# Will this change to a Trainium2 kernel pass its check?

The kernel runs 3 model parts in a row (opt, t5dec, granited) on the 8 cores of one Trainium2 chip. It is written with Tile and Bass and kept as a source tree under src/, which a build step joins into one file. The check builds it, runs it in the instruction-level simulator with the race detector on, and compares the outputs with a reference. The source before the change passes.

## The change

~~~diff
--- a/src/t5dec/cross_attn.py
+++ b/src/t5dec/cross_attn.py
@@ -34,8 +34,8 @@
     k.dve.reciprocal(k.total[h][:], k.total[h][:])
     divide_rows(engine, k.prob[h][:], k.total[h][:])
 def cross_transpose(k, h, banks):
-    for half, bank in enumerate(banks):
-        ps = k.bank(bank[0], [P, 4, P], BF16, bank[1])
+    for half, (name, number) in enumerate(banks):
+        ps = k.bank(name, [P, 4, P], BF16, number)
         blocks = range(4 * half, 4 * half + 4)
         turn(k.nc, ps, [k.prob[h][:, b * P : (b + 1) * P] for b in blocks], k.const.ident)
         evacuate(k.nc, "act" if half else "dve", k.prob_t[h][:, 4 * half : 4 * half + 4, :], ps[:])
--- a/src/t5dec/cross_out.py
+++ b/src/t5dec/cross_out.py
@@ -10,7 +10,7 @@
         pairs = [(cols[:, 2 * r + pair, c, :], mix(r)) for r in range(N_CORES)]
         chain(k.nc, ps[c][:], pairs, opens=pair == 0, closes=pair == 1)
 def cross_residual_gain(k):
-    k.x2_gain = k.early.at(12288, "t5dec.x2_gain", [P, 2, T], F32)
+    k.x2_gain = k.stage_tile("x2_gain", [P, 2, T], F32)
     for c in range(2):
         k.dve.tensor_scalar(out=k.x2_gain[:, c, :], in0=k.x2[:, c, :], scalar1=k.gain_m[:, c : c + 1], scalar2=None, op0=ALU.mult)
 def cross_output(k, half, ps, meanwhile):
--- a/src/t5dec/ffn.py
+++ b/src/t5dec/ffn.py
@@ -32,9 +32,9 @@
         chain(k.nc, k.gu[i][:, n, tok], pairs, opens=half != 1 and n == 0, skip_group_check=True)
 def ffn_gate(k, i):
     scale = k.r_m[:].rearrange("p h t -> p (h t)").unsqueeze(1).to_broadcast([P, 2, T])
-    gu = k.early.at(1024 * i, f"t5dec.gu{i}", [P, 2, T], F32)
+    gu = k.stage_tile(f"gu{i}", [P, 2, T], F32)
     k.dve.tensor_tensor(out=gu[:], in0=k.gu[i][:], in1=scale, op=ALU.mult)
-    act = k.early.at(8192 + 512 * i, f"t5dec.act{i}", [P, T], F32)
+    act = k.stage_tile(f"act{i}", [P, T], F32)
     k.act.activation(act[:], gu[:, 0, :], ACTF.Gelu_apprx_tanh)
     k.gated[i] = act, gu
 def ffn_product(k, i):
@@ -44,7 +44,7 @@
     k.ex.gather(f"hid{i}", (k.hid_g[i][:], hid[:]))
 def ffn_last_tile(k, i, banks):
     ps = [k.bank(name, [P, T], number=number) for name, number in banks]
-    gelu = k.early.at(1024 * i, "t5dec.gelu_last", [P, 2, T], F32)
+    gelu = k.stage_tile(f"gu{i}", [P, 2, T], F32)
     hid = k.tile(f"hid{i}", [P, T], BF16)
     r_m = k.r_m[:].rearrange("p h t -> p (h t)")
     for n, name in enumerate(("w_g", "w_u")):
--- a/src/t5dec/input.py
+++ b/src/t5dec/input.py
@@ -14,7 +14,7 @@
     k.x_own = k.tile("x_own", [P, OWN], BF16)
     k.dve.tensor_copy(k.x_own[:], handed.own(k.rank(k.dve)))
 def input_norm(k):
-    junk = k.early.at(4096, "t5dec.junk", [P, D], BF16)
+    junk = k.stage_tile("junk", [P, D], BF16)
     ssq, tmp = k.tile("ssq_a", [P, 2], F32), k.tile("tmp_a", [P, 4], F32)
     for h in range(2):
         half = slice(1024 * h, 1024 * h + 1024)
@@ -50,7 +50,7 @@
     k.dve.tensor_copy(gains[:].rearrange("p (n c) -> p c n", n=2), ps[:])
     k.gain_c, k.gain_m = gains[:, 0:2], gains[:, 2:4]
 def input_transpose(k):
-    k.h_t = k.early.at(12288, "t5dec.h_t", [P, KT, T], BF16)
+    k.h_t = k.stage_tile("h_t", [P, KT, T], BF16)
     for half in range(2):
         ps, tiles = k.bank("turn", [P, 8, P], BF16, half), slice(8 * half, 8 * half + 8)
         turn(k.nc, ps, [k.handed.tile(8 * half + j) for j in range(8)], k.const.ident)
--- a/src/t5dec/layer.py
+++ b/src/t5dec/layer.py
@@ -1,5 +1,5 @@
-from src.common.names import GELU, P, SQRT
-from src.t5dec.config import TH
+from src.common.names import BF16, GELU, P, SQRT
+from src.t5dec.config import CH, S, TH
 from src.t5dec.cross_attn import (
     cross_exp, cross_mix_a, cross_mix_b, cross_normalise, cross_query, cross_scores, cross_transpose,
 )
@@ -43,7 +43,9 @@
     values_pipeline(k, (1, 2, 3, 4))
     cross_query(k)
     k.stream.until("t5dec.w_dn")
-    k.place_attention()
+    k.prob = [k.stage_tile(f"prob{h}", [P, S], BF16) for h in range(4)]
+    k.prob_t = [k.stage_tile(f"prob_t{h}", [P, CH, P], BF16) for h in range(4)]
+    k.scores, k.total = [], []
     cross_scores(k, 0)
     cross_exp(k, 0)
     cross_exp(k, 1)
--- a/src/t5dec/mem_kv.py
+++ b/src/t5dec/mem_kv.py
@@ -12,11 +12,11 @@
     def evacuation():
         evacuate(k.nc, engine, k.mem_t[:, c, 8 * half : 8 * half + 8, :], ps[:])
     return lambda: (transposes(), evacuation()), transposes, evacuation
-def unit_keys(k, chunks, pair, bank, engine):
+def unit_keys(k, chunks, pair, name, engine):
     ps, first, n = [], chunks[0], len(chunks)
     def part(half):
         if half == 0:
-            ps.append(k.bank(bank[0], [P, n, P], number=bank[1]))
+            ps.append(k.bank(name, [P, n, P], number=pair))
         w, cols = k.weight(f"w_ck{half}"), slice(pair * P, (pair + 1) * P)
         pairs = [(w[:, j, cols], k.mem_t[:, first : first + n, 8 * half + j, :]) for j in range(8)]
         chain(k.nc, ps[0][:], pairs, opens=half == 0, closes=half == 1)
@@ -51,6 +51,6 @@
     for chunks in ((0,), (1,), (2,), (3,), (4, 5), (6, 7)):
         for pair, which in enumerate("ab"):
             name = "K" + "".join(map(str, chunks)) + which
-            bank = ("chain" if chunks == (1,) else "fill"), pair
+            bank = "chain" if chunks == (1,) else "fill"
             k.units[name], k.units[f"{name}0"], k.units[f"{name}1"] = unit_keys(k, chunks, pair, bank, "act")
 
--- a/src/t5dec/plan.py
+++ b/src/t5dec/plan.py
@@ -5,6 +5,11 @@
 from src.t5dec import config
 from src.t5dec.config import CH, FT, S, T, TH, W
 from src.t5dec.loads import MARKS, Loads
+EARLY = {
+    "junk": 4, "s_self": 8, "p_self": 10, "pt_self": 11, "h_t": 12,
+    **{f"prob{h}": 2 * h for h in range(4)}, **{f"prob_t{h}": 8 + 2 * h for h in range(4)}, "x2_gain": 12,
+    **{f"gu{i}": i for i in range(5)}, **{f"act{i}": 8 + i / 2 for i in range(4)},
+}
 class T5dec(Layer):
     ARRIVALS = config.ARRIVALS
     def __init__(self, program, ins, out):
@@ -35,10 +40,8 @@
         self.mem_t = self.area("mem_t").tile("t5dec.mem_t", [P, CH, KT, P], BF16)
         self.qk_t = tile("qk_t", [P, 4, T], BF16)
         self.x2, self.x3 = (tile(name, [P, 2, T], F32) for name in ("x2", "x3"))
-    def place_attention(self):
-        self.prob = [self.early.at(2 * KIB * h, f"t5dec.prob{h}", [P, S], BF16) for h in range(4)]
-        self.prob_t = [self.early.at(8 * KIB + 2 * KIB * h, f"t5dec.prob_t{h}", [P, 8, P], BF16) for h in range(4)]
-        self.scores, self.total = [], []
+    def stage_tile(self, name, shape, dtype):
+        return self.early.at(int(EARLY[name] * KIB), f"t5dec.{name}", shape, dtype)
     def weight(self, name):
         return self.stream[f"t5dec.{name}"]
     def by_parity(self, name, j):
--- a/src/t5dec/self_attn.py
+++ b/src/t5dec/self_attn.py
@@ -26,8 +26,8 @@
     pe_fence(k.nc, ps[0][:], ps[1][:], k.qk_t[:])
     for pair in range(2):
         pair_scores(k.nc, [ps[i][:, pair, :] for i in range(2)], k.qk_t[:, pair, :], k.qk_t[:, 2 + pair, :])
-    s = k.early.at(8192, "t5dec.s_self", [P, 4, P], F32)
-    k.p_self = k.early.at(10240, "t5dec.p_self", [P, 4, P], BF16)
+    s = k.stage_tile("s_self", [P, 4, P], F32)
+    k.p_self = k.stage_tile("p_self", [P, 4, P], BF16)
     neg, total = (k.tile(name, [P, 4], F32) for name in ("neg_self", "l_self"))
     causal = k.const.causal.unsqueeze(1).to_broadcast([P, 2, P])
     for i in range(2):
@@ -43,7 +43,7 @@
 def self_transpose(k):
     pt = k.bank("chain", [P, 4, P], BF16, 2)
     turn(k.nc, pt, [k.p_self[:, n, :] for n in range(4)], k.const.ident)
-    k.pt_self = k.early.at(11264, "t5dec.pt_self", [P, 4, P], BF16)
+    k.pt_self = k.stage_tile("pt_self", [P, 4, P], BF16)
     k.dve.tensor_copy(k.pt_self[:], pt[:])
 def self_mix(k):
     mix = k.bank("chain", [P, 2 * T], number=3)
~~~

## Review

The diff reroutes every k.early.at placement through stage_tile and a module-level table EARLY. The offsets in the removed and added lines look equal, so the questions are who else uses early, EARLY, stage_tile, place_attention, KIB or the name gelu_last anywhere in src/, and where the area and its at method are defined.

~~~text
$ grep -rnE '\bearly\b|EARLY|stage_tile|place_attention|gelu_last|KIB =|KIB,|def at\b|def area\b|def bank\b|prob_t|k\.scores|k\.total' src
src/schedule.py:26:        opt_stages.prefetch(opt, t5dec.loads.early())
src/common/layer.py:29:    def area(self, name):
src/common/layer.py:37:    def bank(self, banks, shape, dtype=F32, number=None):
src/common/arena.py:4:KIB = 1024
src/common/arena.py:17:        "mem_t": (100, 132), "early": (132, 148), "state": (148, 202.6875), "vectors": (204, TOP / KIB),
src/common/arena.py:42:    def at(self, offset, name, shape, dtype):
src/common/arena.py:54:    def area(self, layer, name):
src/common/arena.py:61:    def bank(self, layer, banks, shape, dtype=F32, number=None):
src/t5dec/cross_attn.py:27:    k.scores += ps
src/t5dec/cross_attn.py:30:    row_max(k.nc, neg[:], k.scores[h][:], k.r_c[:])
src/t5dec/cross_attn.py:31:    exp_rows(k.nc, k.prob[h][:], k.scores[h][:], neg[:], total[:], k.r_c[:])
src/t5dec/cross_attn.py:32:    k.total.append(total)
src/t5dec/cross_attn.py:34:    k.dve.reciprocal(k.total[h][:], k.total[h][:])
src/t5dec/cross_attn.py:35:    divide_rows(engine, k.prob[h][:], k.total[h][:])
src/t5dec/cross_attn.py:41:        evacuate(k.nc, "act" if half else "dve", k.prob_t[h][:, 4 * half : 4 * half + 4, :], ps[:])
src/t5dec/cross_attn.py:44:    pe_fence(k.nc, ps[:], k.v[:], k.prob_t[2 * pair][:], k.prob_t[2 * pair + 1][:])
src/t5dec/cross_attn.py:46:    blocks = [(values[:, b], [k.prob_t[2 * pair + i][:, b, tok] for i in range(2)]) for b in range(CH)]
src/t5dec/layer.py:46:    k.place_attention()
src/t5dec/plan.py:13:        self.early = self.area("early")
src/t5dec/plan.py:38:    def place_attention(self):
src/t5dec/plan.py:39:        self.prob = [self.early.at(2 * KIB * h, f"t5dec.prob{h}", [P, S], BF16) for h in range(4)]
src/t5dec/plan.py:40:        self.prob_t = [self.early.at(8 * KIB + 2 * KIB * h, f"t5dec.prob_t{h}", [P, 8, P], BF16) for h in range(4)]
src/t5dec/self_attn.py:29:    s = k.early.at(8192, "t5dec.s_self", [P, 4, P], F32)
src/t5dec/self_attn.py:30:    k.p_self = k.early.at(10240, "t5dec.p_self", [P, 4, P], BF16)
src/t5dec/self_attn.py:46:    k.pt_self = k.early.at(11264, "t5dec.pt_self", [P, 4, P], BF16)
src/t5dec/cross_out.py:13:    k.x2_gain = k.early.at(12288, "t5dec.x2_gain", [P, 2, T], F32)
src/t5dec/ffn.py:35:    gu = k.early.at(1024 * i, f"t5dec.gu{i}", [P, 2, T], F32)
src/t5dec/ffn.py:37:    act = k.early.at(8192 + 512 * i, f"t5dec.act{i}", [P, T], F32)
src/t5dec/ffn.py:47:    gelu = k.early.at(1024 * i, "t5dec.gelu_last", [P, 2, T], F32)
src/t5dec/loads.py:38:    def early(self):
src/t5dec/input.py:17:    junk = k.early.at(4096, "t5dec.junk", [P, D], BF16)
src/t5dec/input.py:53:    k.h_t = k.early.at(12288, "t5dec.h_t", [P, KT, T], BF16)
~~~

The grep lists every k.early.at placement and shows that no other file in src/ holds EARLY or stage_tile. It points to src/common/arena.py, where at stands on line 42, area on 54, and the early range 132 to 148 on line 17. Does at order a new tile behind older overlapping ones by offset, by name or by creation order, and do names have to be unique?

~~~text
$ cat -n src/common/arena.py | sed -n '1,80p'
1	from math import prod
2	from concourse import mybir
3	from src.common.names import F32, PSUM
4	KIB = 1024
5	BANK = 2048
6	UNIT = 32
7	DMA_UNIT = 256
8	TOP = 212_608
9	AREAS = {
10	    "program": {"const": (0, 4)},
11	    "opt": {
12	        "w2": (4, 36), "w3": (36, 68), "w0": (68, 100), "w1": (100, 132),
13	        "state": (132, 204),
14	    },
15	    "t5dec": {
16	        "weights": (4, 100),
17	        "mem_t": (100, 132), "early": (132, 148), "state": (148, 202.6875), "vectors": (204, TOP / KIB),
18	    },
19	    "granited": {
20	        "weights": (4, 156),
21	        "state": (156, 200.5), "consts": (202.6875, TOP / KIB),
22	        "first_x": (200.5, 202.6875), "gate": (200.5, 202.6875),
23	    },
24	}
25	BANKS = {
26	    "opt": {"acc": (0, 5), "s": (5, 2), "t": (7, 1)},
27	    "t5dec": {"turn": (0, 2), "fill": (2, 2), "chain": (4, 4)},
28	    "granited": {"chain": (0, 4), "keys": (4, 4)},
29	}
30	def size_of(shape, dtype):
31	    return prod(shape[1:]) * mybir.dt.size(dtype)
32	class Area:
33	    def __init__(self, arena, name, start, end):
34	        self.arena, self.name, self.start, self.next, self.end = arena, name, start, start, end
35	    def take(self, size, align=UNIT):
36	        first = -(-self.next // align) * align
37	        self.next = first + -(-size // UNIT) * UNIT
38	        assert self.next <= self.end, f"area {self.name} is {self.next - self.end} bytes too small"
39	        return first
40	    def tile(self, name, shape, dtype, align=UNIT):
41	        return self.arena.place(name, shape, dtype, self.take(size_of(shape, dtype), align))
42	    def at(self, offset, name, shape, dtype):
43	        assert self.start + offset + size_of(shape, dtype) <= self.end, f"{name} reaches beyond {self.name}"
44	        return self.arena.place(name, shape, dtype, self.start + offset)
45	    def ring(self, name, shape, dtype, turns, align=UNIT):
46	        size = -(-size_of(shape, dtype) // align) * align
47	        first = self.take(size * turns, align)
48	        return lambda: self.arena.place(name, shape, dtype, first, turns)
49	class Arena:
50	    def __init__(self, tc, enter):
51	        self.sbuf = enter(tc.sbuf_pool(name="arena", bufs=1))
52	        self.psum = enter(tc.tile_pool(name="banks", bufs=1, space=PSUM))
53	        self.count = 0
54	    def area(self, layer, name):
55	        return Area(self, f"{layer}.{name}", *(int(kib * KIB) for kib in AREAS[layer][name]))
56	    def place(self, name, shape, dtype, offset, turns=1):
57	        self.count += 1
58	        align = DMA_UNIT if offset % DMA_UNIT == 0 else None
59	        tag = f"{name}.ring" if turns > 1 else f"{name}.{self.count}"
60	        return self.sbuf.tile(shape, dtype, name=f"{name}.{self.count}", tag=tag, bufs=turns, offset=offset, align_bytes=align)
61	    def bank(self, layer, banks, shape, dtype=F32, number=None):
62	        self.count += 1
63	        (first, turns), name = BANKS[layer][banks], f"{layer}.{banks}"
64	        if number is not None:
65	            assert 0 <= number < turns, f"{name} has no bank {number}"
66	            first, turns = first + number, 1
67	        tag = f"{name}.ring" if turns > 1 else f"{name}.{self.count}"
68	        return self.psum.tile(shape, dtype, name=f"{name}.{self.count}", tag=tag, bufs=turns, offset=BANK * first)
~~~

Line 44 of arena.py places a tile by byte offset alone and lines 57 to 60 number every name, so a reused name such as gu4 cannot collide there. The diff adds BF16, CH and S to the imports of src/t5dec/layer.py and the module global EARLY to src/t5dec/plan.py, and src/build.py joins modules into one file. How does the join treat imports and equal top-level names such as S or CH?

~~~text
$ cat -n src/build.py | sed -n '1,75p'
1	"""Joins the modules under src/ into the graded kernel file: python src/build.py [output file].
2	
3	The modules import each other as usual, by full path: "from src.common.arena import place", "from src.common import arena".
4	The walk starts at src/main.py. In the joined file each module's top-level names get the module's path as a prefix, so two
5	modules may use the same name. Not supported: "import *", imports of src modules inside a function, look-ups of a
6	module's names by string (globals(), getattr on a module), assignments to another module's names.
7	"""
8	import ast
9	import json
10	import sys
11	from pathlib import Path
12	
13	SRC = Path(__file__).resolve().parent
14	NAME = (SRC / "NAME").read_text().strip()
15	FUNCS = (ast.FunctionDef, ast.AsyncFunctionDef, ast.Lambda)
16	COMPS = (ast.ListComp, ast.SetComp, ast.DictComp, ast.GeneratorExp)
17	
18	
19	def path_of(module):
20	    return SRC.parent / (module.replace(".", "/") + ".py")
21	
22	
23	def bound(nodes):
24	    """Names that these statements bind in their own scope."""
25	    out, todo = set(), list(nodes)
26	    while todo:
27	        n = todo.pop()
28	        if isinstance(n, (ast.FunctionDef, ast.AsyncFunctionDef, ast.ClassDef)):
29	            out.add(n.name)
30	        elif isinstance(n, (ast.Import, ast.ImportFrom)):
31	            out |= {(a.asname or a.name).split(".")[0] for a in n.names}
32	        elif isinstance(n, COMPS):
33	            todo += [x for x in ast.walk(n) if isinstance(x, ast.NamedExpr)]
34	        elif not isinstance(n, ast.Lambda):
35	            if isinstance(n, ast.Name) and not isinstance(n.ctx, ast.Load):
36	                out.add(n.id)
37	            if isinstance(n, (ast.ExceptHandler, ast.MatchAs, ast.MatchStar)) and n.name:
38	                out.add(n.name)
39	            todo += ast.iter_child_nodes(n)
40	    return out
41	
42	
43	class Module:
44	    def __init__(self, name):
45	        self.name, self.text = name, path_of(name).read_text()
46	        self.tree = ast.parse(self.text, str(path_of(name)))
47	        self.prefix = "" if name == "src.main" else name.removeprefix("src.").replace(".", "_") + "__"
48	        self.names, self.modules, self.drop, self.edits, self.strong, self.futures = {}, {}, [], [], set(), []
49	        for n in ast.walk(self.tree):
50	            ours = isinstance(n, ast.ImportFrom) and (n.level or (n.module or "").split(".")[0] == "src")
51	            ours = ours or isinstance(n, ast.Import) and any(a.name.split(".")[0] == "src" for a in n.names)
52	            if ours and (n not in self.tree.body or getattr(n, "level", 0)):
53	                sys.exit(f"{path_of(name)}:{n.lineno}: import src modules at the top of the file, by full path")
54	            if ours:
55	                self.drop.append(n)
56	                for a in n.names:
57	                    if isinstance(n, ast.Import):
58	                        if not a.asname:
59	                            sys.exit(f"{path_of(name)}:{n.lineno}: write 'import {a.name} as x'")
60	                        self.modules[a.asname] = a.name
61	                    elif path_of(f"{n.module}.{a.name}").exists():
62	                        self.modules[a.asname or a.name] = f"{n.module}.{a.name}"
63	                    else:
64	                        self.names[a.asname or a.name] = (n.module, a.name, n.lineno)
65	            elif isinstance(n, ast.ImportFrom) and n.module == "__future__":
66	                self.drop.append(n)
67	        self.own = bound(n for n in self.tree.body if n not in self.drop)
68	        self.imports = list(dict.fromkeys([m for m, _, _ in self.names.values()] + list(self.modules.values())))
69	
70	    def resolve(self, name, at):
71	        if name in self.own:
72	            return self.name, self.prefix + name
73	        if name not in self.names:
74	            sys.exit(f"{at}: {self.name} has no name {name}")
75	        module, there, line = self.names[name]
~~~

The first grep showed place_attention called on line 46 of src/t5dec/layer.py, and the diff unfolds that call in place with S, CH and BF16 imported. What order do the stages that place early tiles run in, and what stands between one placement and the next around that line?

~~~text
$ cat -n src/t5dec/layer.py | sed -n '1,80p'
1	from src.common.names import GELU, P, SQRT
2	from src.t5dec.config import TH
3	from src.t5dec.cross_attn import (
4	    cross_exp, cross_mix_a, cross_mix_b, cross_normalise, cross_query, cross_scores, cross_transpose,
5	)
6	from src.t5dec.cross_out import cross_output, cross_output_part, cross_residual_gain
7	from src.t5dec.ffn import ffn_down, ffn_factor, ffn_factor_rows, ffn_gate, ffn_last_tile, ffn_product, ffn_tile
8	from src.t5dec.input import (
9	    input_gain, input_norm, input_norm_row, input_transpose, own_gains, own_residual, take_x,
10	)
11	from src.t5dec.mem_kv import mem_kv_units, values_pipeline
12	from src.t5dec.self_attn import project_qk, project_v, self_mix, self_output, self_scores, self_transpose
13	def begin(k, handed):
14	    k.place_tiles()
15	    mem_kv_units(k)
16	    take_x(k, handed)
17	def self_attention(k):
18	    k.fill("T0a T0b T1a T1b T2a T2b T3a T3b K0a K0b K1a K1b")
19	    input_gain(k)
20	    input_transpose(k)
21	    input_norm(k)
22	    project_qk(k, 0, "w_q")
23	    input_norm_row(k)
24	    own_residual(k)
25	    own_gains(k)
26	    k.fill("K2a K2b")
27	    project_qk(k, 1, "w_k")
28	    project_v(k)
29	    k.fill("K3a")
30	    self_scores(k)
31	    k.fill("K3b T4a T4b")
32	    self_transpose(k)
33	    k.fill("T5a-")
34	    self_mix(k)
35	    k.fill("T5a+ T5b T6a T6b K45a K45b")
36	    k.stream.until("t5dec.w_g")
37	    k.fill("T7a T7b K67a K67b")
38	    self_output(k, "V0a")
39	    k.stream.until("t5dec.w_u")
40	    k.fill("V0b")
41	def cross_attention(k):
42	    k.dve.memset(k.y_g[:, 1:, :], 0.0)
43	    values_pipeline(k, (1, 2, 3, 4))
44	    cross_query(k)
45	    k.stream.until("t5dec.w_dn")
46	    k.place_attention()
47	    cross_scores(k, 0)
48	    cross_exp(k, 0)
49	    cross_exp(k, 1)
50	    k.fill("V5a V5b V6a")
51	    cross_scores(k, 1)
52	    cross_normalise(k, 0, k.pool)
53	    cross_exp(k, 2)
54	    cross_normalise(k, 1, k.pool)
55	    cross_exp(k, 3)
56	    cross_normalise(k, 2, k.dve)
57	    cross_normalise(k, 3, k.dve)
58	    k.fill("V6b V7a V7b")
59	    turn, chain = ([(name, n) for n in range(4)] for name in ("turn", "chain"))
60	    cross_transpose(k, 0, turn[:2])
61	    cross_transpose(k, 1, chain[:2])
62	    cross_transpose(k, 2, chain[2:])
63	    cross_mix_a(k, 0, 0)
64	    cross_transpose(k, 3, turn[:2])
65	    cross_mix_b(k, 0, 1)
66	    cross_mix_a(k, 1, 0)
67	    cross_mix_b(k, 1, 1)
68	    cross_residual_gain(k)
69	    k.act.preload_act_table_set(SQRT)
70	    co = [[k.bank(name, [P, TH], number=n) for name, n in banks] for banks in ((chain[0], chain[3]), (chain[1], turn[1]))]
71	    cross_output_part(k, co[0], 0, 0)
72	    cross_output_part(k, co[0], 0, 1)
73	    cross_output(k, 0, co[0], lambda: cross_output_part(k, co[1], 1, 0))
74	    cross_output_part(k, co[1], 1, 1)
75	    cross_output(k, 1, co[1], lambda: None)
76	def feed_forward(k):
77	    k.gu, k.gated = {}, {}
78	    ffn_factor(k)
79	    k.act.preload_act_table_set(GELU)
80	    for half in range(2):
~~~

Lines 43 to 75 of src/t5dec/layer.py show the cross_attention stages in order and the unfolded lines would sit exactly at line 46; build.py line 4 says each module's top-level names get the module's path as a prefix. Lines 76 to 80 open feed_forward, which calls ffn_gate and ffn_last_tile from the diff. Which values of i reach ffn_gate and ffn_last_tile, so that the EARLY keys gu0 to gu4 and act0 to act3 suffice?

~~~text
$ cat -n src/t5dec/layer.py | sed -n '76,115p'
76	def feed_forward(k):
77	    k.gu, k.gated = {}, {}
78	    ffn_factor(k)
79	    k.act.preload_act_table_set(GELU)
80	    for half in range(2):
81	        for i in range(2):
82	            ffn_tile(k, i, ("fill", i), half)
83	    ffn_factor_rows(k, 3)
84	    ffn_gate(k, 0)
85	    ffn_gate(k, 1)
86	    ffn_product(k, 0)
87	    ffn_product(k, 1)
88	    for i in (2, 3):
89	        ffn_tile(k, i, ("chain", i - 2))
90	        ffn_gate(k, i)
91	        ffn_product(k, i)
92	    ffn_last_tile(k, 4, (("chain", 2), ("turn", 0)))
93	    ffn_down(k)
~~~

Lines 80 to 92 of src/t5dec/layer.py pass 0 to 3 to ffn_gate and 4 to ffn_last_tile, so gu0 to gu4 and act0 to act3 cover the keys, and gu4 lands on 4 KiB like gelu_last before. The diff puts EARLY and stage_tile into src/t5dec/plan.py. Does plan.py hold KIB and the layer's tile order there, and is the class free of another stage_tile?

~~~text
$ cat -n src/t5dec/plan.py | sed -n '1,60p'
1	from src.common.arena import KIB
2	from src.common.exchange import Landings
3	from src.common.layer import Layer
4	from src.common.names import BF16, F32, KT, N_CORES, P, U16
5	from src.t5dec import config
6	from src.t5dec.config import CH, FT, S, T, TH, W
7	from src.t5dec.loads import MARKS, Loads
8	class T5dec(Layer):
9	    ARRIVALS = config.ARRIVALS
10	    def __init__(self, program, ins, out):
11	        super().__init__(program, "t5dec", ins, out)
12	        self.loads = Loads(self)
13	        self.early = self.area("early")
14	        self.units, self.sq = {}, []
15	        self.stream.expect(*MARKS)
16	        self.stream.add(self.loads.late())
17	        vectors = self.area("vectors")
18	        self.g_a_rows = vectors.tile("t5dec.g_a_rows", [2, 1024], BF16)
19	        self.own_gain_rows = vectors.tile("t5dec.own_gain_rows", [2, W], BF16)
20	    def place_tiles(self):
21	        tile = self.tile
22	        self.landings = Landings(self)
23	        landing = self.landings.place
24	        self.mix_g = landing("mix_g", [P, N_CORES, 2 * T])
25	        self.x2_land = landing("x2_g", [P, N_CORES, 2 * T + 4], U16)
26	        self.x2_g = self.x2_land[:].bitcast(BF16)
27	        self.cmix_a = [landing(f"cmix_a{h}", [P, N_CORES, TH]) for h in range(2)]
28	        self.cmix_b = landing("cmix_b", [P, N_CORES, 2 * TH])
29	        self.kt = tile("kt", [P, 2, S], BF16)
30	        self.y_g = landing("y_g", [P, N_CORES, W])
31	        self.v = tile("v", [P, CH, W], BF16)
32	        self.x3_land = landing("x3_g", [P, 2, N_CORES, 2 * TH + 4], U16)
33	        self.x3_g = self.x3_land[:].bitcast(BF16)
34	        self.hid_g = [landing(f"hid_g{i}", [P, N_CORES, T]) for i in range(FT)]
35	        self.mem_t = self.area("mem_t").tile("t5dec.mem_t", [P, CH, KT, P], BF16)
36	        self.qk_t = tile("qk_t", [P, 4, T], BF16)
37	        self.x2, self.x3 = (tile(name, [P, 2, T], F32) for name in ("x2", "x3"))
38	    def place_attention(self):
39	        self.prob = [self.early.at(2 * KIB * h, f"t5dec.prob{h}", [P, S], BF16) for h in range(4)]
40	        self.prob_t = [self.early.at(8 * KIB + 2 * KIB * h, f"t5dec.prob_t{h}", [P, 8, P], BF16) for h in range(4)]
41	        self.scores, self.total = [], []
42	    def weight(self, name):
43	        return self.stream[f"t5dec.{name}"]
44	    def by_parity(self, name, j):
45	        slot, c = divmod(j, 2)
46	        return self.weight(f"{name}{slot % 2}")[:, slot // 2 * 2 + c, :]
47	    def fill(self, tokens):
48	        for token in tokens.split():
49	            self.units.pop(token)()
50	def feature_tiles(x):
51	    return x.rearrange("t (h q s) -> t h s q", h=2, s=8)
~~~

plan.py line 1 imports KIB, and lines 8 to 51 hold no other stage_tile; lines 39 and 40 give the old offsets and the literal 8 where the new line says CH. The diff also unpacks bank pairs in cross_transpose and passes unit_keys a bank name with pair as its number. Are CH 8 and S 1024 in the config, and who calls these two functions with which arguments?

~~~text
$ grep -rnE '^(CH|S|T|TH|FT|D|W|OWN|KT|P|BF16|KIB)\b.*=|^[A-Z, 0-9_]+ = |unit_keys|cross_transpose|\.units\[|p_self|pt_self|x2_gain|h_t\b' src/t5dec
src/t5dec/cross_attn.py:36:def cross_transpose(k, h, banks):
src/t5dec/config.py:2:T = 128
src/t5dec/config.py:3:TH = T // 2
src/t5dec/config.py:4:S = 1024
src/t5dec/config.py:5:CH = S // 128
src/t5dec/config.py:6:W = 256
src/t5dec/config.py:7:FF = 640
src/t5dec/config.py:8:FT = FF // 128
src/t5dec/config.py:9:EPS = 1e-6
src/t5dec/config.py:10:SCALE = 0.125
src/t5dec/config.py:11:ARRIVALS = 14
src/t5dec/layer.py:4:    cross_exp, cross_mix_a, cross_mix_b, cross_normalise, cross_query, cross_scores, cross_transpose,
src/t5dec/layer.py:60:    cross_transpose(k, 0, turn[:2])
src/t5dec/layer.py:61:    cross_transpose(k, 1, chain[:2])
src/t5dec/layer.py:62:    cross_transpose(k, 2, chain[2:])
src/t5dec/layer.py:64:    cross_transpose(k, 3, turn[:2])
src/t5dec/plan.py:9:    ARRIVALS = config.ARRIVALS
src/t5dec/self_attn.py:12:        chain(k.nc, ps[:, cols], [(k.by_parity(name, j)[:, cols], k.h_t[:, j, :]) for j in range(KT)])
src/t5dec/self_attn.py:21:    chain(k.nc, ps[:], [(k.h_t[:, j, :], k.by_parity("w_v", j)) for j in range(KT)])
src/t5dec/self_attn.py:30:    k.p_self = k.early.at(10240, "t5dec.p_self", [P, 4, P], BF16)
src/t5dec/self_attn.py:39:            exp_rows(k.nc, k.p_self[:, n, :], s[:, n, :], neg[:, n : n + 1], total[:, n : n + 1], k.sc_a[:])
src/t5dec/self_attn.py:42:        divide_rows(k.dve, k.p_self[:, n, :], total[:, n : n + 1])
src/t5dec/self_attn.py:45:    turn(k.nc, pt, [k.p_self[:, n, :] for n in range(4)], k.const.ident)
src/t5dec/self_attn.py:46:    k.pt_self = k.early.at(11264, "t5dec.pt_self", [P, 4, P], BF16)
src/t5dec/self_attn.py:47:    k.dve.tensor_copy(k.pt_self[:], pt[:])
src/t5dec/self_attn.py:50:    pe_fence(k.nc, mix[:], k.pt_self[:], k.v_self[:])
src/t5dec/self_attn.py:53:        pair_mix(k.nc, mix[:, cols], [(k.v_self[:, cols], [k.pt_self[:, 2 * i + pair, :] for i in range(2)])])
src/t5dec/cross_out.py:13:    k.x2_gain = k.early.at(12288, "t5dec.x2_gain", [P, 2, T], F32)
src/t5dec/cross_out.py:15:        k.dve.tensor_scalar(out=k.x2_gain[:, c, :], in0=k.x2[:, c, :], scalar1=k.gain_m[:, c : c + 1], scalar2=None, op0=ALU.mult)
src/t5dec/cross_out.py:28:    add_scaled(k.nc, outs, [one[:] for one in ps], k.gain_m, [k.x2_gain[:, c, tok] for c in range(2)])
src/t5dec/mem_kv.py:15:def unit_keys(k, chunks, pair, bank, engine):
src/t5dec/mem_kv.py:49:            k.units[name], k.units[f"{name}-"], k.units[f"{name}+"] = unit_transpose(k, c, half, half, engine)
src/t5dec/mem_kv.py:50:        k.units[f"V{c}a"], k.units[f"V{c}b"] = unit_values(k, c, c % 2, "act")
src/t5dec/mem_kv.py:55:            k.units[name], k.units[f"{name}0"], k.units[f"{name}1"] = unit_keys(k, chunks, pair, bank, "act")
src/t5dec/loads.py:5:OFFSET = {
src/t5dec/loads.py:10:MARKS = ("t5dec.mix", "t5dec.x2", "t5dec.x3b", "t5dec.hid4", "t5dec.y")
src/t5dec/loads.py:11:LANES = 7
src/t5dec/input.py:53:    k.h_t = k.early.at(12288, "t5dec.h_t", [P, KT, T], BF16)
src/t5dec/input.py:58:        k.dve.tensor_tensor(out=k.h_t[:, tiles, :], in0=ps[:], in1=gain, op=ALU.mult)
~~~

config.py lines 2 to 8 give T 128, S 1024, CH 8 and FT 5, so the literal 8 and CH agree; layer.py lines 60 to 64 pass two pairs each, and mem_kv.py line 55 is the caller of unit_keys. Does any line of unit_keys still use the removed parameter bank, or does its new parameter name get rebound before part runs?

~~~text
$ cat -n src/t5dec/mem_kv.py | sed -n '1,57p'
1	from src.common.matmul import chain, evacuate, turn
2	from src.common.names import BF16, KT, P
3	from src.t5dec.config import CH, W
4	from src.t5dec.plan import feature_tiles
5	def unit_transpose(k, c, half, bank, engine):
6	    ps = None
7	    def transposes():
8	        nonlocal ps
9	        ps = k.bank("turn", [P, 8, P], BF16, bank)
10	        src = feature_tiles(k.weight(f"mem{c}")[:])
11	        turn(k.nc, ps, [src[:, half, j, :] for j in range(8)], k.const.ident)
12	    def evacuation():
13	        evacuate(k.nc, engine, k.mem_t[:, c, 8 * half : 8 * half + 8, :], ps[:])
14	    return lambda: (transposes(), evacuation()), transposes, evacuation
15	def unit_keys(k, chunks, pair, bank, engine):
16	    ps, first, n = [], chunks[0], len(chunks)
17	    def part(half):
18	        if half == 0:
19	            ps.append(k.bank(bank[0], [P, n, P], number=bank[1]))
20	        w, cols = k.weight(f"w_ck{half}"), slice(pair * P, (pair + 1) * P)
21	        pairs = [(w[:, j, cols], k.mem_t[:, first : first + n, 8 * half + j, :]) for j in range(8)]
22	        chain(k.nc, ps[0][:], pairs, opens=half == 0, closes=half == 1)
23	        if half == 1:
24	            out = k.kt[:, pair, first * P : (first + n) * P].rearrange("p (c t) -> p c t", c=n)
25	            evacuate(k.nc, engine, out, ps[0][:])
26	    return lambda: (part(0), part(1)), lambda: part(0), lambda: part(1)
27	def value_pairs(k, c, tiles):
28	    w = k.weight("w_cv")
29	    return [(k.mem_t[:, c, j, :], w[:, j, :]) for j in tiles]
30	def unit_values(k, c, bank, engine):
31	    ps = None
32	    def first():
33	        nonlocal ps
34	        ps = k.bank("fill", [P, W], number=bank)
35	        chain(k.nc, ps[:], value_pairs(k, c, range(8)), closes=False)
36	    def second():
37	        chain(k.nc, ps[:], value_pairs(k, c, range(8, KT)), opens=False)
38	        evacuate(k.nc, engine, k.v[:, c, :], ps[:])
39	    return first, second
40	def values_pipeline(k, chunks):
41	    banks = [k.bank("fill", [P, W], number=n) for n in range(2)]
42	    fill = lambda c: lambda ps: chain(k.nc, ps[:], value_pairs(k, c, range(KT)))
43	    empty = lambda c: lambda ps: k.act.copy(k.v[:, c, :], ps[:])
44	    k.pipeline.run([(fill(c), k.act, empty(c)) for c in chunks], banks, [k.mem_t, k.weight("w_cv")], [k.v])
45	def mem_kv_units(k):
46	    for c in range(CH):
47	        for half, part in enumerate("ab"):
48	            name, engine = f"T{c}{part}", "dve" if c >= 4 and half == 0 else "act"
49	            k.units[name], k.units[f"{name}-"], k.units[f"{name}+"] = unit_transpose(k, c, half, half, engine)
50	        k.units[f"V{c}a"], k.units[f"V{c}b"] = unit_values(k, c, c % 2, "act")
51	    for chunks in ((0,), (1,), (2,), (3,), (4, 5), (6, 7)):
52	        for pair, which in enumerate("ab"):
53	            name = "K" + "".join(map(str, chunks)) + which
54	            bank = ("chain" if chunks == (1,) else "fill"), pair
55	            k.units[name], k.units[f"{name}0"], k.units[f"{name}1"] = unit_keys(k, chunks, pair, bank, "act")
~~~

unit_keys reads bank on line 19 alone, where the diff puts name and number=pair, and the parameter name is not rebound in part on lines 17 to 25. The first grep pointed to src/common/layer.py lines 29 and 37 for area and bank. Do these pass name, shape, dtype and number through to the arena in the argument order that the diff uses?

~~~text
$ cat -n src/common/layer.py | sed -n '1,60p'
1	from src.common.arena import UNIT, Arena
2	from src.common.consts import Consts
3	from src.common.exchange import Exchange
4	from src.common.names import F32
5	from src.common.pipeline import Pipeline
6	from src.common.stream import Stream
7	class Program:
8	    def __init__(self, tc, enter):
9	        self.tc, self.nc = tc, tc.nc
10	        self.arena, self.stream, self.ex, self.pipeline = Arena(tc, enter), Stream(tc), Exchange(tc), Pipeline(tc)
11	        self.const = Consts(tc.nc, self.arena.area("program", "const"))
12	        self.ranks = {}
13	    def rank(self, engine):
14	        if id(engine) not in self.ranks:
15	            self.ranks[id(engine)] = engine.snap(engine.partition_id())
16	        return self.ranks[id(engine)]
17	class Layer:
18	    ARRIVALS = 0
19	    def __init__(self, program, name, ins, out):
20	        self.name, self.ins, self.out, self.rank = name, ins, out, program.rank
21	        self.tc, self.nc = program.tc, program.nc
22	        self.arena, self.stream, self.ex, self.const = program.arena, program.stream, program.ex, program.const
23	        self.pipeline = program.pipeline
24	        nc = self.nc
25	        self.pe, self.dve, self.act, self.pool, self.sp = nc.tensor, nc.vector, nc.scalar, nc.gpsimd, nc.sync
26	        self.state, self.rings = self.area("state"), {}
27	    def block(self):
28	        return self.ex.block(self.landings, self.ARRIVALS)
29	    def area(self, name):
30	        return self.arena.area(self.name, name)
31	    def tile(self, name, shape, dtype, align=UNIT):
32	        return self.state.tile(f"{self.name}.{name}", shape, dtype, align)
33	    def twice(self, name, shape, dtype, align=UNIT, area=None):
34	        if name not in self.rings:
35	            self.rings[name] = (area or self.state).ring(f"{self.name}.{name}", shape, dtype, 2, align)
36	        return self.rings[name]()
37	    def bank(self, banks, shape, dtype=F32, number=None):
38	        return self.arena.bank(self.name, banks, shape, dtype, number)
~~~

common/layer.py lines 37 and 38 pass banks, shape, dtype and number straight through, so both calls keep their bank. The build docstring spoke of prefixes, and the diff adds a top-level dict with comprehensions and f-strings over h and i and imports S into layer.py. How does build.py rewrite names inside comprehensions, f-strings and function scopes, and would it refuse any of these?

~~~text
$ cat -n src/build.py | sed -n '75,150p'
75	        module, there, line = self.names[name]
76	        return load(module).resolve(there, f"{path_of(self.name)}:{line}")
77	
78	    def edit(self, line, col, old, new):
79	        if new != old:
80	            self.edits.append((line, col, old, new))
81	
82	    def visit(self, n, scopes, top):
83	        """scopes: the local names of the enclosing functions; top: whether n runs when the module is loaded."""
84	        local = lambda name: any(name in s for s in scopes)
85	        at = f"{path_of(self.name)}:{getattr(n, 'lineno', 0)}"
86	        if isinstance(n, ast.Attribute) and isinstance(n.value, ast.Name) and n.value.id in self.modules and not local(n.value.id):
87	            assert isinstance(n.ctx, ast.Load) and n.lineno == n.end_lineno, f"{at}: not supported"
88	            home, new = load(self.modules[n.value.id]).resolve(n.attr, at)
89	            self.edits.append((n.lineno, n.col_offset, n.end_col_offset, new))
90	            top and self.strong.add(home)
91	            return
92	        if isinstance(n, ast.Name):
93	            if not local(n.id) and (n.id in self.own or n.id in self.names):
94	                home, new = self.resolve(n.id, at)
95	                self.edit(n.lineno, n.col_offset, n.id, new)
96	                top and self.strong.add(home)
97	            return
98	        if isinstance(n, (ast.Import, ast.ImportFrom)):
99	            if not scopes and self.prefix:
100	                for a in n.names:
101	                    short = (a.asname or a.name).split(".")[0]
102	                    if a.asname or "." not in a.name:
103	                        self.edits.append((a.lineno, a.col_offset, a.end_col_offset, f"{a.name} as {self.prefix}{short}"))
104	                    else:
105	                        self.edits.append((a.lineno, a.col_offset, a.end_col_offset, f"{a.name}, {short} as {self.prefix}{short}"))
106	            return
107	        if isinstance(n, ast.Global):
108	            self.edits.append((n.lineno, n.col_offset, n.end_col_offset, "global " + ", ".join(self.prefix + x for x in n.names)))
109	            return
110	        if isinstance(n, (ast.FunctionDef, ast.AsyncFunctionDef, ast.ClassDef)) and not local(n.name) and n.name in self.own:
111	            line = self.text.split("\n")[n.lineno - 1].encode()
112	            self.edit(n.lineno, line.index(n.name.encode(), line.index(b"class " if isinstance(n, ast.ClassDef) else b"def ", n.col_offset) + 4), n.name, self.prefix + n.name)
113	        if isinstance(n, FUNCS):
114	            a = n.args
115	            args = [*a.posonlyargs, *a.args, *a.kwonlyargs, *filter(None, (a.vararg, a.kwarg))]
116	            outer = [*a.defaults, *filter(None, a.kw_defaults), *getattr(n, "decorator_list", ())]
117	            outer += [x for x in (*(y.annotation for y in args), getattr(n, "returns", None)) if x]
118	            for x in outer:
119	                self.visit(x, scopes, top)
120	            body = n.body if isinstance(n.body, list) else [n.body]
121	            mine = bound(body) | {x.arg for x in args}
122	            mine -= {g for x in ast.walk(n) if isinstance(x, ast.Global) for g in x.names}
123	            inner = [s for s in scopes if not isinstance(s, frozenset)] + [mine]
124	            for x in body:
125	                self.visit(x, inner, False)
126	        elif isinstance(n, ast.ClassDef):
127	            for x in (*n.bases, *n.keywords, *n.decorator_list):
128	                self.visit(x, scopes, top)
129	            for x in n.body:
130	                self.visit(x, [*scopes, frozenset(bound(n.body))], top)
131	        elif isinstance(n, COMPS):
132	            self.visit(n.generators[0].iter, scopes, top)
133	            mine = {x.id for g in n.generators for x in ast.walk(g.target) if isinstance(x, ast.Name)}
134	            inner = [s for s in scopes if not isinstance(s, frozenset)] + [mine]
135	            for x in ast.iter_child_nodes(n):
136	                if x is n.generators[0]:
137	                    for y in (x.target, *x.ifs):
138	                        self.visit(y, inner, top)
139	                else:
140	                    self.visit(x, inner, top)
141	        else:
142	            for x in ast.iter_child_nodes(n):
143	                self.visit(x, scopes, top)
144	
145	    def joined(self):
146	        lines = [x.encode() for x in self.text.rstrip("\n").split("\n")]
147	        for line, col, old, new in sorted(set(self.edits), reverse=True):
148	            end = old if isinstance(old, int) else col + len(old.encode())
149	            lines[line - 1] = lines[line - 1][:col] + new.encode() + lines[line - 1][end:]
150	        for n in self.drop:
~~~

build.py lines 92 to 97 and 131 to 140 keep comprehension targets such as h and i local and rename EARLY through own names, so the join has no visible reason to refuse. The diff renames gelu_last to gu4 in src/t5dec/ffn.py. Does any line of ffn_last_tile or ffn_gate keep reading a variable or placement that the diff altered, with another shape or reach?

~~~text
$ cat -n src/t5dec/ffn.py | sed -n '20,75p'
20	def ffn_columns(w, j, i):
21	    return w[:, j, 4 * P :] if i == 4 else w[:, j, 2 * P * (i // 2) + i % 2 : 2 * P * (i // 2) + 2 * P : 2]
22	def x3_tile(k, j, half=None):
23	    x = k.x3_g[:, :, j // 2, j % 2 * TH : (j % 2 + 1) * TH]
24	    return x if half is None else x[:, half, :]
25	def ffn_tile(k, i, bank, half=None):
26	    if half in (None, 0):
27	        k.gu[i] = k.bank(bank[0], [P, 2, T], number=bank[1])
28	    tok = slice(0, T) if half is None else slice(TH * half, TH * half + TH)
29	    for n, name in enumerate(("w_g", "w_u")):
30	        w = k.weight(name)
31	        pairs = [(ffn_columns(w, j, i), x3_tile(k, j, half)) for j in range(KT)]
32	        chain(k.nc, k.gu[i][:, n, tok], pairs, opens=half != 1 and n == 0, skip_group_check=True)
33	def ffn_gate(k, i):
34	    scale = k.r_m[:].rearrange("p h t -> p (h t)").unsqueeze(1).to_broadcast([P, 2, T])
35	    gu = k.early.at(1024 * i, f"t5dec.gu{i}", [P, 2, T], F32)
36	    k.dve.tensor_tensor(out=gu[:], in0=k.gu[i][:], in1=scale, op=ALU.mult)
37	    act = k.early.at(8192 + 512 * i, f"t5dec.act{i}", [P, T], F32)
38	    k.act.activation(act[:], gu[:, 0, :], ACTF.Gelu_apprx_tanh)
39	    k.gated[i] = act, gu
40	def ffn_product(k, i):
41	    act, gu = k.gated[i]
42	    hid = k.tile(f"hid{i}", [P, T], BF16)
43	    k.dve.tensor_tensor(out=hid[:], in0=act[:], in1=gu[:, 1, :], op=ALU.mult)
44	    k.ex.gather(f"hid{i}", (k.hid_g[i][:], hid[:]))
45	def ffn_last_tile(k, i, banks):
46	    ps = [k.bank(name, [P, T], number=number) for name, number in banks]
47	    gelu = k.early.at(1024 * i, "t5dec.gelu_last", [P, 2, T], F32)
48	    hid = k.tile(f"hid{i}", [P, T], BF16)
49	    r_m = k.r_m[:].rearrange("p h t -> p (h t)")
50	    for n, name in enumerate(("w_g", "w_u")):
51	        w = k.weight(name)
52	        chain(k.nc, ps[n][:], [(ffn_columns(w, j, i), x3_tile(k, j)) for j in range(KT)])
53	        if n == 0:
54	            k.dve.tensor_tensor(out=gelu[:, 0, :], in0=ps[0][:], in1=r_m, op=ALU.mult)
55	            k.act.activation(gelu[:, 1, :], gelu[:, 0, :], ACTF.Gelu_apprx_tanh)
56	            k.dve.tensor_tensor(out=gelu[:, 0, :], in0=gelu[:, 1, :], in1=r_m, op=ALU.mult)
57	    k.dve.tensor_tensor(out=hid[:], in0=ps[1][:], in1=gelu[:, 0, :], op=ALU.mult)
58	    k.stream.mark(f"t5dec.hid{i}")
59	    k.ex.gather(f"hid{i}", (k.hid_g[i][:], hid[:]))
60	def ffn_down(k):
61	    ps = [k.bank("fill", [P, T], number=c) for c in range(2)]
62	    cols = every_other(k.weight("w_dn")[:])
63	    inner = [(r, c) for r in range(N_CORES) for c in range(2)]
64	    outer = [(r, c) for c in range(2) for r in range(N_CORES)]
65	    for i in range(FT):
66	        for r, c in outer if i == FT - 1 else inner:
67	            k.pe.matmul(
68	                ps[c][:], cols[:, FT * r + i, c, :], k.hid_g[i][:, r, :],
69	                start=i == 0 and r == 0, stop=i == FT - 1 and r == N_CORES - 1,
70	            )
71	    y = k.tile("y", [P, 2, T], BF16)
72	    pt = [k.bank("turn", [P, P], BF16, c) for c in range(2)]
73	    own = k.y_g[:, 0, :].rearrange("t (p c) -> t c p", c=2)
74	    for c in range(2):
75	        k.dve.tensor_tensor(out=y[:, c, :], in0=ps[c][:], in1=k.x3[:, c, :], op=ALU.add)
~~~

ffn.py lines 45 to 59 use gelu through its own variable with shape [P, 2, T], so the placement name and nothing else changes there. arena.py line 60 hands name, tag and offset to the pool's tile method, where a different base name could still matter. Does the Tile library in lib/ sort or match by tile name or tag when it orders overlapping placements?

~~~text
$ grep -rnE 'tag_to|by_tag|sorted\(.*(name|tag)|def sbuf_pool|align_bytes|tag in |name in self' lib/concourse
(library or docs, not printed)
~~~

The last lines showed tag-keyed tables in lib/concourse/tile_autobufs.py, but 89 matches exceed what was printed, so they do not show whether the base name orders anything; that stays open and weighs little, since arena.py lines 57 to 60 give each tile placed by at a tag of its own by a counter. The other hazards are closed on lines read. Does the changed kernel pass the check?

## Verdict

1. The change moves the early offsets from literals into EARLY in KiB, unfolds place_attention at line 46 of layer.py, renames gelu_last to gu4, and unpacks bank pairs.
2. Shared bytes: arena.py line 44 places by offset. junk 4 KiB is 4096, s_self 8 is 8192, p_self 10 is 10240, pt_self 11 is 11264, h_t and x2_gain 12 are 12288. prob is 2h and prob_t is 8 + 2h, as in plan.py lines 39 and 40. gu is i, and act is 8 + i/2, which equals 8192 + 512i bytes. The last tile has i = 4 (layer.py line 92), so gu4 keeps 4096. Shapes stay: CH = 1024 // 128 = 8 (config.py lines 4 and 5).
3. Missing key: layer.py lines 84 to 92 give gates 0 to 3 and last tile 4; the keys cover them.
4. Order and waits: the placements stay at the same points, in the same sequence, with the same readers and writers, so no wait moves.
5. Banks: mem_kv.py lines 54 and 55 passed the name with pair as number; number=pair keeps it. cross_transpose unpacks the same pairs from layer.py lines 59 to 64.
6. Join: build.py lines 92 to 97 and 131 to 140 handle EARLY and its comprehension variables.
7. Open: whether Tile uses base names for ordering was not shown; the counter in arena.py lines 57 to 60 keeps the tags of the early tiles unique, so a failure is unlikely. The heaviest risk, a shifted offset, comes out equal.

Forecast: passes.

## The check

~~~text
tile_stack_opt_t5dec_granited.py: 50 modules, 2453 lines
Relative error of output 0 in the simulator: 5.267e-03
Relative error of output 1 in the simulator: 6.748e-03
Relative error of output 2 in the simulator: 7.742e-03
1 passed
~~~

## What the pass rests on

The check passed with relative errors of 5.267e-03, 6.748e-03 and 7.742e-03; whether base names order anything was not shown by that output. The offsets in EARLY now carry the placement alone, and s_self at 8 and p_self at 10 lie next to each other. Which instructions read s_self and write p_self, and in which order do they stand?

~~~text
$ cat -n src/t5dec/self_attn.py | sed -n '22,56p'
22	    k.v_self = k.tile("v_self", [P, W], BF16)
23	    k.act.activation(k.v_self[:], ps[:], ACTF.Copy, scale=k.r_a[:])
24	def self_scores(k):
25	    ps = [k.bank("chain", [P, 2, P], number=i) for i in range(2)]
26	    pe_fence(k.nc, ps[0][:], ps[1][:], k.qk_t[:])
27	    for pair in range(2):
28	        pair_scores(k.nc, [ps[i][:, pair, :] for i in range(2)], k.qk_t[:, pair, :], k.qk_t[:, 2 + pair, :])
29	    s = k.stage_tile("s_self", [P, 4, P], F32)
30	    k.p_self = k.stage_tile("p_self", [P, 4, P], BF16)
31	    neg, total = (k.tile(name, [P, 4], F32) for name in ("neg_self", "l_self"))
32	    causal = k.const.causal.unsqueeze(1).to_broadcast([P, 2, P])
33	    for i in range(2):
34	        two = slice(2 * i, 2 * i + 2)
35	        k.dve.tensor_tensor(out=s[:, two, :], in0=ps[i][:], in1=causal, op=ALU.subtract)
36	        k.dve.tensor_reduce(out=neg[:, two], in_=s[:, two, :], axis=AXIS.X, op=ALU.max)
37	        scale_max(k.nc, neg[:, two], k.sc_a[:])
38	        for n in (2 * i, 2 * i + 1):
39	            exp_rows(k.nc, k.p_self[:, n, :], s[:, n, :], neg[:, n : n + 1], total[:, n : n + 1], k.sc_a[:])
40	    k.dve.reciprocal(total[:], total[:])
41	    for n in range(4):
42	        divide_rows(k.dve, k.p_self[:, n, :], total[:, n : n + 1])
43	def self_transpose(k):
44	    pt = k.bank("chain", [P, 4, P], BF16, 2)
45	    turn(k.nc, pt, [k.p_self[:, n, :] for n in range(4)], k.const.ident)
46	    k.pt_self = k.stage_tile("pt_self", [P, 4, P], BF16)
47	    k.dve.tensor_copy(k.pt_self[:], pt[:])
48	def self_mix(k):
49	    mix = k.bank("chain", [P, 2 * T], number=3)
50	    pe_fence(k.nc, mix[:], k.pt_self[:], k.v_self[:])
51	    for pair in range(2):
52	        cols = slice(pair * P, (pair + 1) * P)
53	        pair_mix(k.nc, mix[:, cols], [(k.v_self[:, cols], [k.pt_self[:, 2 * i + pair, :] for i in range(2)])])
54	    mix_t = k.tile("mix_t", [P, 2 * T], BF16)
55	    k.dve.tensor_copy(mix_t[:], mix[:])
56	    k.stream.mark("t5dec.mix")
~~~

self_attn.py lines 29 to 39 answer the question: exp_rows reads s and is given p_self as output, and both tiles are placed on lines 29 and 30 before any use. An offset of 8 for p_self would lay it over live bytes of s_self. What do docs/ say Tile does when a tile at a fixed offset overlaps an older one still in use?

~~~text
$ grep -rnE 'overlap|sbuf_pool|offset=' docs
(library or docs, not printed)
~~~

The grep pointed to docs/trainium-docs/programming-models/02-tile.md lines 48 to 65, where overlap of hand-placed tiles is allowed and Tile adds waits at the first write. This read follows from that line. What happens when an older tile is used again, or is still needed by the instruction that first writes the tile over it?

~~~text
$ cat -n docs/trainium-docs/programming-models/02-tile.md | sed -n '44,72p'
(library or docs, not printed)
~~~

The Tile page, lines 48 to 63, showed that a first write over an older hand-placed tile waits for that tile's last use, and that an instruction reading one and writing the other stops the build. self_attn.py line 39 passes s as input and p_self as output of exp_rows. With p_self moved onto s_self in EARLY, does the build stop there?

The EARLY table now holds the offsets that keep live tiles of the early area apart. s_self [P, 4, P] in F32 takes 4 x 128 x 4 = 2048 bytes from 8 KiB, so it ends at 10 KiB, where p_self begins. With p_self at 8, it lies on bytes of s_self. The first write of p_self by exp_rows (self_attn.py line 39) must wait for the last use of s_self, which is a later exp_rows for another n and cannot come first. The kernel should fail in Tile's scheduler at the build, with a wait on itself.

~~~diff
--- a/src/t5dec/plan.py
+++ b/src/t5dec/plan.py
@@ -6,7 +6,7 @@
 from src.t5dec.config import CH, FT, S, T, TH, W
 from src.t5dec.loads import MARKS, Loads
 EARLY = {
-    "junk": 4, "s_self": 8, "p_self": 10, "pt_self": 11, "h_t": 12,
+    "junk": 4, "s_self": 8, "p_self": 8, "pt_self": 11, "h_t": 12,
     **{f"prob{h}": 2 * h for h in range(4)}, **{f"prob_t{h}": 8 + 2 * h for h in range(4)}, "x2_gain": 12,
     **{f"gu{i}": i for i in range(5)}, **{f"act{i}": 8 + i / 2 for i in range(4)},
 }
~~~

Deadlock at the build: Tile's scheduler reports a deadlock on tile slots, with an instruction from exp_rows waiting to write p_self until s_self is released, and the 8 cores never run.

~~~text
tile_stack_opt_t5dec_granited.py: 50 modules, 2453 lines
E   concourse.bass_interp.DeadlockException: Deadlock detected!
E   Tile t5dec.w_u.554_11291 (needed by I-14998, InstRemoteWaitInc from src/common/stream.py:52) is waiting for a slot of tag 't5dec.w_u.554' (without tag= or offset=, a tile's tag is its name) of pool 'arena' (bufs=1); live tiles on the bytes of that tag's free slots: t5dec.w_ck0.320_5398, t5dec.w_ck1.357_6016.
E   Tile t5dec.p_self.528_11007 (needed by I-11013, InstActivation from src/common/softmax.py:11) is waiting for a slot of tag 't5dec.p_self.528' (without tag= or offset=, a tile's tag is its name) of pool 'arena' (bufs=1); live tiles on the bytes of that tag's free slots: t5dec.s_self.527_11006.
E   If tiles on the same bytes must be live at the same time, give one of them other bytes, for example with offset= or a larger ring window.
Core 0 deadlocked waiting for tile slot t5dec.w_u.554_11291 (space=SB, bytes=2621440, tag=Some("t5dec.w_u.554_arena_97")) in I-14998
Core 0 deadlocked waiting for tile slot t5dec.p_self.528_11007 (space=SB, bytes=131072, tag=Some("t5dec.p_self.528_arena_97")) in I-11013
(cores stuck: [0]; every core's waits and its program are in check.log)
1 failed
~~~

## Why

The changed kernel passed. EARLY in src/t5dec/plan.py gives, through stage_tile, the byte offsets that the early.at calls gave before, and the calls of k.bank keep their names and numbers. The pass isolates none of these.

The last run changed p_self's offset alone, from 10 to 8 KiB. s_self takes 4 x 128 x 4 = 2048 bytes per partition from 8 KiB, so p_self then began on its first byte, while exp_rows (src/t5dec/self_attn.py line 39) reads s_self and writes p_self. Tile's scheduler stopped the build: the activation from src/common/softmax.py:11 needed p_self's slot while s_self was live there. A w_u wait was reported too; the runs do not isolate its cause.

In these runs, p_self starting at the end of s_self held, and p_self starting on s_self's first byte deadlocked at the build.

Read before the verdict: src/common/arena.py:1-80, src/build.py:1-75, src/t5dec/layer.py:1-80, src/t5dec/layer.py:76-115, src/t5dec/plan.py:1-60, src/t5dec/mem_kv.py:1-57, src/common/layer.py:1-60, src/build.py:75-150, src/t5dec/ffn.py:20-75.
